# Will this change to a Trainium2 kernel pass its check?

The kernel runs 3 model parts in a row (gptneo, yuan, nllbd) on the 8 cores of one Trainium2 chip. It is written with Tile and Bass and kept as a source tree under src/, which a build step joins into one file. The check builds it, runs it in the instruction-level simulator with the race detector on, and compares the outputs with a reference. The source before the change passes.

## The change

~~~diff
--- a/src/common/layout.py
+++ b/src/common/layout.py
@@ -10,7 +10,7 @@
     "x1": (106 * K, 2 * K, "load", "norm"),
     "xn": (108 * K, 4 * K, "norm", "norm"),
     "h": (112 * K, 4 * K, "norm", "up"),
-    "hid": (116 * K, 2 * K, "up", "down"),
+    **{f"g_hid{m}": (116 * K + 256 * m, 256, "up", "down") for m in range(8)},
     "part": (118 * K, 4 * K, "down", "sum0"),
     **{f"w_{n}": (128 * K + 8 * K * i, 8 * K, "load", "qkv") for i, n in enumerate("qkv")},
     "y0_t": (112 * K, 4 * K, "qkv", "qkv"),
@@ -60,7 +60,7 @@
     "wf3_0": (170 * K, 2 * K, "part", "selfproj"),
     "wf3_1": (172 * K, 2 * K, "part", "selfproj"),
     "wf3_2": (174 * K, 2 * K, "part", "selfproj"),
-    "wf3_3": (158 * K, 2 * K, "ln2", "cross"),
+    "wf3_3": (158 * K, 2 * K, "crossfold", "cross"),
     "wf3_up": (40 * K, 8 * K, "crossout", "mlp"),
     "x_blk": (203 * K, 512, "load", "sum0"),
     "y0_blk": (203 * K + 512, 512, "sum0", "qkv"),
@@ -145,7 +145,7 @@
     "s3_1": (1, 1, "selfmix", "selfmix"),
     "p3_t": (2, 1, "selfmix", "selfmix"),
     "mix3": (3, 1, "selfmix", "selfmix"),
-    "fold_cq": (3, 1, "ln2", "ln2"),
+    "fold_cq": (3, 1, "crossfold", "crossfold"),
     "mem_t0": (0, 1, "memory", "memory"),
     "mem_t1": (1, 1, "memory", "memory"),
     "mem_t2": (2, 1, "memory", "memory"),
--- a/src/common/pipe.py
+++ b/src/common/pipe.py
@@ -1,25 +1,36 @@
 ENGINES = ("dve", "act")
+class Step:
+    def __init__(self, bank, fill, turn, empty, ready, out):
+        self.bank, self.fill, self.turn, self.empty, self.ready, self.out = bank, fill, turn, empty, ready, out
 class Pipe:
     def __init__(self, env, name, sets=2):
         self.env, self.name, self.runs = env, name, 0
         alloc = env.tc.alloc_semaphore
         self.sets = [{e: alloc(f"{name}_{e}{i}") for e in ("pe", *ENGINES)} for i in range(sets)]
-    def run(self, steps, reads, outs, empty_reads=()):
+    def run(self, steps, reads, empty_reads=()):
         nc, sem = self.env.nc, self.sets[self.runs % len(self.sets)]
         self.runs += 1
+        with self.env.tc.tile_critical(name=f"{self.name}{self.runs}", done=self._done(sem, steps, reads, empty_reads)):
+            for step in steps:
+                step.fill().then_inc(sem["pe"], 1)
+            seen = {0: -1, 1: -1}
+            for step in steps:
+                if step.ready > seen[step.turn]:
+                    (nc.scalar if step.turn else nc.vector).wait_ge(sem["pe"], step.ready + 1)
+                    seen[step.turn] = step.ready
+                step.empty().then_inc(sem[ENGINES[step.turn]], 1)
+    @staticmethod
+    def _done(sem, steps, reads, empty_reads):
         done = {(sem["pe"], len(steps)): [t[:] for t in reads]}
-        for turn, e in enumerate(ENGINES):
-            mine = [bank for bank, _, t, _, _ in steps if t == turn]
-            if mine:
-                tiles = {id(t): t for t in (*mine, *outs, *empty_reads)}
-                done[(sem[e], len(mine))] = [t[:] for t in tiles.values()]
-        with self.env.tc.tile_critical(name=f"{self.name}{self.runs}", done=done):
-            for _, fill, _, _, _ in steps:
-                fill().then_inc(sem["pe"], 1)
-            seen = {0: -1, 1: -1}
-            for _, _, turn, empty, ready in steps:
-                if ready > seen[turn]:
-                    (nc.scalar if turn else nc.vector).wait_ge(sem["pe"], ready + 1)
-                    seen[turn] = ready
-                empty().then_inc(sem[ENGINES[turn]], 1)
+        last, count = {}, {0: 0, 1: 0}
+        for step in steps:
+            count[step.turn] += 1
+            for tile in (step.bank, step.out):
+                last[id(tile), step.turn] = tile, count[step.turn]
+        for turn, n in count.items():
+            for tile in empty_reads if n else ():
+                last[id(tile), turn] = tile, n
+        for (_, turn), (tile, n) in last.items():
+            done.setdefault((sem[ENGINES[turn]], n), []).append(tile[:])
+        return done
 
--- a/src/gptneo/down.py
+++ b/src/gptneo/down.py
@@ -1,6 +1,6 @@
 from functools import partial
 from src.common.env import P
-from src.common.pipe import Pipe
+from src.common.pipe import Pipe, Step
 from src.common.turn import copy
 from src.gptneo.config import D, MT
 def run(env, hid):
@@ -9,7 +9,7 @@
     part = env.sbuf("part", [P, D])
     def matmul(n, m):
         w = env.w_down[m // 2][:, m % 2, n * 512 : (n + 1) * 512]
-        return nc.tensor.matmul(banks[n][:], hid[:, m, :], w, start=m == 0, stop=m == MT - 1)
+        return nc.tensor.matmul(banks[n][:], hid[m][:], w, start=m == 0, stop=m == MT - 1)
     def fill(n):
         for m in range(MT - 1 if n == 0 else 0):
             for each in range(4):
@@ -17,7 +17,7 @@
         return matmul(n, MT - 1)
     def empty(n):
         return copy(env, n, part[:, n * 512 : (n + 1) * 512], banks[n][:])
-    steps = [(banks[n], partial(fill, n), n % 2, partial(empty, n), n) for n in range(4)]
-    Pipe(env, "down", 1).run(steps, [*env.w_down, hid], [part])
+    steps = [Step(banks[n], partial(fill, n), n % 2, partial(empty, n), n, part) for n in range(4)]
+    Pipe(env, "down", 1).run(steps, [*env.w_down, *hid])
     return part
 
--- a/src/gptneo/up.py
+++ b/src/gptneo/up.py
@@ -1,11 +1,11 @@
 from functools import partial
 from src.common.env import ACT, P
-from src.common.pipe import Pipe
+from src.common.pipe import Pipe, Step
 from src.gptneo.config import KT, MT
 def run(env, k, h):
     nc = env.nc
     banks = [env.psum(f"up{b}", [P, MT // 2, P]) for b in range(2)]
-    hid = env.sbuf("hid", [P, MT, P])
+    hid = [env.sbuf(f"g_hid{m}", [P, P]) for m in range(MT)]
     bias = k.vecs1["gptneo_b_up"]
     def matmul(m, j):
         return nc.tensor.matmul(
@@ -19,10 +19,9 @@
         return matmul(m, KT - 1)
     def empty(m):
         return nc.scalar.activation(
-            out=hid[:, m, :], in_=banks[m // 4][:, m % 4, :], func=ACT.Gelu_apprx_tanh, bias=bias[:, m : m + 1]
+            out=hid[m][:], in_=banks[m // 4][:, m % 4, :], func=ACT.Gelu_apprx_tanh, bias=bias[:, m : m + 1]
         )
-    order = [(m, 4 * (m // 4) + 3) for m in range(MT)]
-    steps = [(banks[m // 4], partial(fill, m), 1, partial(empty, m), ready) for m, ready in order]
-    Pipe(env, "up", 1).run(steps, [*env.w_up, h], [hid], [k.vecs1.tile])
+    steps = [Step(banks[m // 4], partial(fill, m), 1, partial(empty, m), m // 4 * 4 + 3, hid[m]) for m in range(MT)]
+    Pipe(env, "up", 1).run(steps, [*env.w_up, h], [k.vecs1.tile])
     return hid
 
--- a/src/nllbd/cross.py
+++ b/src/nllbd/cross.py
@@ -2,14 +2,14 @@
 from src.nllbd import attend
 from src.nllbd import fold as folding
 from src.nllbd.config import KT
-def run(env, k, xch, res, mem):
-    w = folding.weights(env, "wf3_3", env.w_att[3], k.gains3["nllbd_g_c"])
+def fold(env, k):
+    env.w_cq3 = folding.weights(env, "wf3_3", env.w_att[3], k.gains3["nllbd_g_c"])
     k.bias_cq = k.stat[:, 47:48]
     row = k.gains3.raw[:, 3 * KT : 4 * KT]
-    add_bias = folding.biases(env, "fold_cq", [(env.w_att[3], 0)], row, k.vecs3["nllbd_b_cq"], k.bias_cq)
+    folding.biases(env, "fold_cq", [(env.w_att[3], 0)], row, k.vecs3["nllbd_b_cq"], k.bias_cq)()
+def run(env, k, xch, res, mem):
     h = attend.normed(env, k, [bank[:] for bank, _ in res], ("c_t0", "c_t1"))
-    add_bias()
-    q = attend.project_t(env, "cq", w, h)
+    q = attend.project_t(env, "cq", env.w_cq3, h)
     q_t = attend.queries(env, k, q, k.bias_cq)
     s = attend.scores(env, k, ("cs_0", "cs_1"), q_t, mem.k_t)
     warm(env, k, "warm_csoft", 4)
--- a/src/nllbd/weights.py
+++ b/src/nllbd/weights.py
@@ -30,10 +30,10 @@
 def second(env, arrived):
     env.stream.hold(arrived)
     env.w_o3.append(_rows_half(env, "w_o", "w_o3", 1))
+    _attention(env, "w_cq")
     outproj.load(env, 1)
 def third(env, arrived):
     env.stream.hold(arrived)
-    _attention(env, "w_cq")
     env.w_co3 = [_rows_half(env, "w_co", "w_co3", half) for half in range(2)]
     env.w_up3 = env.sbuf("w_up3", [P, KT, HID])
     env.stream.load(env.w_up3, _rows(env, "w_up"))
--- a/src/schedule.py
+++ b/src/schedule.py
@@ -33,13 +33,13 @@
             cache.turn(c)
         for c in range(6):
             vals.load(c)
-        warm(env, k, "warm_qkv", 20)
+        warm(env, k, "warm_qkv", 13)
         q = qkv.project(env, k, y0)
         qkv.scale(env, k, q)
         cache.turn(5)
         qkv.turn(env, k, q)
+        qkv.operand(env, k, q)
         cache.turn(6)
-        qkv.operand(env, k, q)
         nllbd_weights.memory(env)
         outproj.load(env, 0)
         for c in (6, 7):
@@ -75,6 +75,7 @@
         nllbd_weights.third(env, heads)
         env.stream.store(env.outs[1][:, 0:1024].rearrange("p (r f) -> p r f", f=128), y1)
         part1 = outproj.partial_sums(env, mix, 1)
+        cross.fold(env, k)
         warm(env, k, "warm_mix", 5)
         selfattn.finish(env, k, res, heads)
         sent1 = outproj.send(xch, part1, 1)
--- a/src/yuan/keys.py
+++ b/src/yuan/keys.py
@@ -1,6 +1,6 @@
 from functools import partial
 from src.common.env import BF16, P
-from src.common.pipe import Pipe
+from src.common.pipe import Pipe, Step
 from src.common.stream import SHORT
 from src.common.turn import copy
 from src.yuan.config import CHUNK, CHUNKS, E, G, SUB, U
@@ -24,8 +24,8 @@
         for i in range(CHUNK):
             n = c * CHUNK + i
             bank = self.env.psum(f"k_t{n % 4}", [P, G, U, SUB], BF16)
-            steps.append((bank, partial(self._fill, bank, c, i), ENGINES[n % 8], partial(self._empty, bank, k_t, n), i))
-        self.pipe.run(steps, [self.raw[c], self.k.ident], [k_t])
+            steps.append(Step(bank, partial(self._fill, bank, c, i), ENGINES[n % 8], partial(self._empty, bank, k_t, n), i, k_t))
+        self.pipe.run(steps, [self.raw[c], self.k.ident])
     def _fill(self, bank, c, i):
         for u in range(U):
             last = self.env.nc.tensor.transpose(bank[:, :, u, :], self.raw[c][:, i, u, :], self.k.ident[:])
--- a/src/yuan/outproj.py
+++ b/src/yuan/outproj.py
@@ -3,7 +3,7 @@
 from src.common.combine import sum_blocks
 from src.common.env import BF16, F32, P
 from src.common.norm import row_stats
-from src.common.pipe import Pipe
+from src.common.pipe import Pipe, Step
 from src.common.turn import copy
 from src.yuan.config import HEADS
 def load(env, half):
@@ -24,8 +24,8 @@
         return last
     def empty(n):
         return copy(env, n, part[:, n * 512 : (n + 1) * 512], banks[n][:])
-    steps = [(banks[n], partial(fill, n), n, partial(empty, n), n) for n in range(2)]
-    Pipe(env, f"yo{half}", 1).run(steps, [mix, w], [part])
+    steps = [Step(banks[n], partial(fill, n), n, partial(empty, n), n, part) for n in range(2)]
+    Pipe(env, f"yo{half}", 1).run(steps, [mix, w])
     return part
 def own_columns(env, y0):
     nc = env.nc
~~~

## Review

The diff edits three rows of src/common/layout.py: hid is split into g_hid0 to g_hid7, and wf3_3 and fold_cq move to a stage named crossfold. Which tiles share their bytes, and where does crossfold stand in the list of stages, in the first 80 lines of that file?

~~~text
$ cat -n src/common/layout.py | sed -n '1,80p'
1	K = 1024
2	STAGES = (
3	    "load", "norm", "up", "down", "keys0", "sum0", "keys1", "qkv", "rope", "keys2", "keys3", "probs", "values", "part", "memory", "sum1",
4	    "ln1", "self", "selfproj", "selfmix", "crossfold", "ln2", "cross", "crossmix", "crossout", "ln3", "mlp", "mlpout", "final",
5	)
6	BUFFERS = {
7	    **{f"g_up{i}": (8 * K * i, 8 * K, "load", "up") for i in range(4)},
8	    **{f"g_down{i}": (32 * K + 8 * K * i, 8 * K, "load", "down") for i in range(4)},
9	    "x0": (104 * K, 2 * K, "load", "norm"),
10	    "x1": (106 * K, 2 * K, "load", "norm"),
11	    "xn": (108 * K, 4 * K, "norm", "norm"),
12	    "h": (112 * K, 4 * K, "norm", "up"),
13	    "hid": (116 * K, 2 * K, "up", "down"),
14	    "part": (118 * K, 4 * K, "down", "sum0"),
15	    **{f"w_{n}": (128 * K + 8 * K * i, 8 * K, "load", "qkv") for i, n in enumerate("qkv")},
16	    "y0_t": (112 * K, 4 * K, "qkv", "qkv"),
17	    "sq_junk": (116 * K, 4 * K, "qkv", "qkv"),
18	    "qk_s": (136 * K, 2 * K, "rope", "keys3"),
19	    "qk_cos": (138 * K, 2 * K, "rope", "keys3"),
20	    "qk_sin": (140 * K, 2 * K, "rope", "keys3"),
21	    "qk_rot": (142 * K, 2 * K, "rope", "keys3"),
22	    **{f"k_raw{i}": (152 * K + 8 * K * i, 8 * K, "load", "keys0") for i in range(3)},
23	    **{f"k_raw{i}": (56 * K - 8 * K * (i - 3), 8 * K, "keys0", "keys1") for i in (3, 4)},
24	    **{f"k_raw{i}": (152 * K + 8 * K * (i - 5), 8 * K, "sum0", "keys3" if i == 7 else "keys2") for i in (5, 6, 7)},
25	    **{f"k_t{i}": (64 * K + 8 * K * i, 8 * K, "keys0" if i < 5 else "keys1" if i < 6 else "keys2", "keys3") for i in range(8)},
26	    "s_t": (112 * K, 1 * K, "probs", "probs"),
27	    "p": (113 * K, 1 * K, "probs", "probs"),
28	    "spread": (148 * K, 4 * K, "rope", "probs"),
29	    "p_blk": (118 * K, 4 * K, "probs", "values"),
30	    "zeros": (205 * K + 544, 1 * K, "load", "final"),
31	    **{f"v_raw{i}": (8 * K * i, 8 * K, "qkv", "values") for i in range(8)},
32	    **{f"w_o_{i}": (128 * K + 4 * K * i, 4 * K, "keys2", "crossout") for i in range(2)},
33	    "mix_t": (125 * K + 512, 512, "values", "crossout"),
34	    "yo_part0": (32 * K, 2 * K, "part", "sum1"),
35	    "yo_part1": (34 * K, 2 * K, "crossfold", "final"),
36	    **{f"w_o3_{i}": (64 * K + 8 * K * i, 8 * K, "values", "selfmix") for i in range(2)},
37	    **{f"w_co3_{i}": (80 * K + 8 * K * i, 8 * K, "part", "crossmix") for i in range(2)},
38	    "w_up3": (96 * K, 8 * K, "part", "mlp"),
39	    "w_down3": (104 * K, 8 * K, "part", "mlp"),
40	    **{f"w_att3_{i}": (136 * K + 2 * K * i, 2 * K, "values", "cross") for i in range(4)},
41	    **{f"w_att3_{i}": (160 * K + 2 * K * (i - 4), 2 * K, "keys3", "ln1") for i in (4, 5)},
42	    "mem": (152 * K, 6 * K, "keys3", "memory"),
43	    "mem_t": (118 * K, 6 * K, "memory", "ln1"),
44	    "kc_t": (124 * K, 768, "self", "cross"),
45	    "vc": (124 * K + 768, 768, "self", "crossmix"),
46	    "rows3": (164 * K, 6 * K, "probs", "final"),
47	    "xn3": (0, 2 * K, "self", "mlp"),
48	    "h3": (2 * K, 2 * K, "self", "mlp"),
49	    "q3_t": (4 * K, 256, "self", "cross"),
50	    "k3_t": (4 * K + 256, 256, "self", "self"),
51	    "v3": (4 * K + 512, 256, "self", "selfmix"),
52	    "mix3": (4 * K + 768, 256, "selfmix", "crossmix"),
53	    "p3": (5 * K, 3 * K, "self", "crossmix"),
54	    "pn3": (8 * K, 1536, "self", "crossmix"),
55	    "pt3": (10 * K, 1536, "selfmix", "crossmix"),
56	    "hid3": (12 * K, 1 * K, "mlp", "mlp"),
57	    "part3": (13 * K, 2 * K, "mlp", "final"),
58	    "blk3": (15 * K, 256, "final", "final"),
59	    "res_b": (16 * K, 2 * K, "mlp", "mlp"),
60	    "wf3_0": (170 * K, 2 * K, "part", "selfproj"),
61	    "wf3_1": (172 * K, 2 * K, "part", "selfproj"),
62	    "wf3_2": (174 * K, 2 * K, "part", "selfproj"),
63	    "wf3_3": (158 * K, 2 * K, "ln2", "cross"),
64	    "wf3_up": (40 * K, 8 * K, "crossout", "mlp"),
65	    "x_blk": (203 * K, 512, "load", "sum0"),
66	    "y0_blk": (203 * K + 512, 512, "sum0", "qkv"),
67	    "y0_own": (203 * K, 512, "qkv", "final"),
68	    "y1_blk0": (204 * K, 288, "sum1", "sum1"),
69	    "y1_blk1": (204 * K + 288, 256, "sum1", "final"),
70	    "v_new": (206 * K + 544, 1 * K, "qkv", "probs"),
71	    "q_bf": (144 * K, 512, "rope", "keys3"),
72	    "q_t": (204 * K + 544, 512, "qkv", "keys3"),
73	    "pv_new": (122 * K, 512, "probs", "values"),
74	    "dot_junk": (144 * K + 512, 512, "rope", "keys3"),
75	    "stat": (205 * K + 32, 256, "load", "final"),
76	    "rx_gptneo_parts": (176 * K, 4 * K, "load", "final"),
77	    "rx_gptneo_y": (180 * K, 4 * K, "load", "final"),
78	    "rx_yuan_parts0": (184 * K, 2 * K, "load", "final"),
79	    "rx_yuan_y0": (186 * K, 2 * K + 192, "load", "final"),
80	    "rx_yuan_parts1": (188 * K + 256, 2 * K, "load", "final"),
~~~

Those lines put wf3_3 at 158 K for 2 K, between mem ending at 158 K and w_att3_4 starting at 160 K; crossfold is line 4, just before ln2; PSUM rows were not shown. The diff changes Pipe.run to take Step objects and drop outs: which lines in src/ construct a Pipe, run one, or name hid, g_hid, fold_cq, crossfold or w_cq?

~~~text
$ grep -rnE 'Pipe\b|pipe\.run|\.run\(steps|\bhid\b|hid3|g_hid|fold_cq|crossfold|w_cq|wf3_3|cross\.|tile_critical' src
src/gptneo/down.py:3:from src.common.pipe import Pipe
src/gptneo/down.py:6:def run(env, hid):
src/gptneo/down.py:12:        return nc.tensor.matmul(banks[n][:], hid[:, m, :], w, start=m == 0, stop=m == MT - 1)
src/gptneo/down.py:21:    Pipe(env, "down", 1).run(steps, [*env.w_down, hid], [part])
src/gptneo/up.py:3:from src.common.pipe import Pipe
src/gptneo/up.py:8:    hid = env.sbuf("hid", [P, MT, P])
src/gptneo/up.py:22:            out=hid[:, m, :], in_=banks[m // 4][:, m % 4, :], func=ACT.Gelu_apprx_tanh, bias=bias[:, m : m + 1]
src/gptneo/up.py:26:    Pipe(env, "up", 1).run(steps, [*env.w_up, h], [hid], [k.vecs1.tile])
src/gptneo/up.py:27:    return hid
src/nllbd/cross.py:6:    w = folding.weights(env, "wf3_3", env.w_att[3], k.gains3["nllbd_g_c"])
src/nllbd/cross.py:9:    add_bias = folding.biases(env, "fold_cq", [(env.w_att[3], 0)], row, k.vecs3["nllbd_b_cq"], k.bias_cq)
src/nllbd/config.py:3:    "nllbd_" + n: (None, ALL) for n in ("w_q", "w_k", "w_v", "w_cq", "w_ck", "w_cv", "w_up")
src/nllbd/config.py:11:ATT = ("w_q", "w_k", "w_v", "w_cq", "w_ck", "w_cv")
src/nllbd/mlp.py:20:    banks = [env.psum(f"hid3_{b}", [P, 2, P]) for b in range(2)]
src/nllbd/mlp.py:21:    hid = env.sbuf("hid3", [P, MT, P])
src/nllbd/mlp.py:34:            out=hid[:, m, :], in0=banks[m // 2][:, m % 2, :], scalar1=bias[:, m : m + 1], scalar2=0.0, op0=ALU.add,
src/nllbd/mlp.py:40:                out[c][:], hid[:, m, :], env.w_down3[:, m, c * 512 : (c + 1) * 512], start=False, stop=m == MT - 1
src/nllbd/weights.py:36:    _attention(env, "w_cq")
src/schedule.py:22:        hid = up.run(env, k, h)
src/schedule.py:23:        part = down.run(env, hid)
src/schedule.py:82:        heads = cross.run(env, k, xch, res, mem)
src/schedule.py:86:        cross.finish(env, k, res, heads)
src/common/pipe.py:2:class Pipe:
src/common/pipe.py:16:        with self.env.tc.tile_critical(name=f"{self.name}{self.runs}", done=done):
src/common/stream.py:14:        with self.tc.tile_critical(name=f"load{self.count}", done={(sem, 16 * len(pairs)): [tile[:]]}):
src/common/stream.py:22:        with self.tc.tile_critical(name=f"small{self.groups}", done={(sem, 16 * len(pairs)): [tile[:]]}):
src/common/layout.py:4:    "ln1", "self", "selfproj", "selfmix", "crossfold", "ln2", "cross", "crossmix", "crossout", "ln3", "mlp", "mlpout", "final",
src/common/layout.py:13:    "hid": (116 * K, 2 * K, "up", "down"),
src/common/layout.py:35:    "yo_part1": (34 * K, 2 * K, "crossfold", "final"),
src/common/layout.py:56:    "hid3": (12 * K, 1 * K, "mlp", "mlp"),
src/common/layout.py:63:    "wf3_3": (158 * K, 2 * K, "ln2", "cross"),
src/common/layout.py:127:    "yo2": (0, 1, "crossfold", "crossfold"),
src/common/layout.py:128:    "yo3": (1, 1, "crossfold", "crossfold"),
src/common/layout.py:148:    "fold_cq": (3, 1, "ln2", "ln2"),
src/common/layout.py:165:    "hid3_0": (2, 1, "mlp", "mlp"),
src/common/layout.py:166:    "hid3_1": (3, 1, "mlp", "mlp"),
src/common/layout.py:173:    "warm_mix": (4, 1, "crossfold", "crossfold"),
src/common/thin.py:7:        with self.env.tc.tile_critical(name=f"{self.name}{self.runs}", done={(self.sem, 1): [t[:] for t in tiles]}):
src/yuan/outproj.py:6:from src.common.pipe import Pipe
src/yuan/outproj.py:28:    Pipe(env, f"yo{half}", 1).run(steps, [mix, w], [part])
(43 lines in all)
~~~

Pipe is used in the shown hits in gptneo/down.py, gptneo/up.py and yuan/outproj.py; the output cut off three hits. fold_cq is bank row line 148, and warm_mix line 173 is also in crossfold, as are yo2 and yo3 at lines 127 and 128. Which PSUM banks do fold_cq and its neighbours hold?

~~~text
$ cat -n src/common/layout.py | sed -n '81,160p'
81	    "rx_yuan_y1": (190 * K + 256, 2 * K, "load", "final"),
82	    "rx_nllbd_self": (192 * K + 256, 2 * K, "load", "final"),
83	    "rx_nllbd_cross": (194 * K + 256, 2 * K, "load", "final"),
84	    "rx_nllbd_parts": (196 * K + 256, 2 * K, "load", "final"),
85	    "rx_nllbd_y": (198 * K + 256, 2 * K, "load", "final"),
86	    "ident": (200 * K + 256, 256, "load", "final"),
87	    "ident_f": (200 * K + 512, 512, "load", "final"),
88	    "ident_8": (205 * K + 288, 256, "load", "final"),
89	    "ones": (201 * K, 256, "load", "final"),
90	    "ones_8": (201 * K + 256, 256, "load", "final"),
91	    "causal": (201 * K + 512, 256, "load", "final"),
92	    "place": (201 * K + 768, 32, "load", "probs"),
93	    "vecs1": (201 * K + 800, 32, "load", "up"),
94	    "vecs3": (201 * K + 832, 64, "load", "final"),
95	    "gains": (202 * K, 192, "load", "final"),
96	    "gains3": (202 * K + 192, 192, "load", "final"),
97	    "trig": (202 * K + 384, 512, "load", "rope"),
98	    "row_down": (122 * K, 512, "load", "sum0"),
99	    "vec_rows1": (122 * K + 512, 256, "load", "load"),
100	    "gains_b": (122 * K + 768, 96, "load", "load"),
101	    "trig_b": (123 * K, 256, "load", "load"),
102	    "vec_rows3": (148 * K, 256, "values", "part"),
103	    "gains3_b": (207 * K + 544, 96, "probs", "ln3"),
104	}
105	BANKS = {
106	    "vec_t1": (2, 1, "load", "load"),
107	    "trig_t": (3, 1, "load", "load"),
108	    "vec_t3": (0, 1, "part", "part"),
109	    "x_t0": (0, 1, "norm", "norm"),
110	    "x_t1": (1, 1, "norm", "norm"),
111	    "up0": (2, 1, "up", "up"),
112	    "up1": (3, 1, "up", "up"),
113	    **{f"down{i}": (4 + i, 1, "down", "down") for i in range(4)},
114	    **{f"k_t{i}": (4 + i, 1, "keys0", "keys3") for i in range(4)},
115	    "y0": (0, 1, "sum0", "sum0"),
116	    "h_t0": (0, 1, "qkv", "qkv"),
117	    "h_t1": (1, 1, "qkv", "qkv"),
118	    "qk": (2, 1, "qkv", "rope"),
119	    "v": (3, 1, "qkv", "keys3"),
120	    "q_t": (0, 1, "rope", "rope"),
121	    "s_t": (0, 1, "keys2", "probs"),
122	    "s": (1, 1, "probs", "probs"),
123	    **{f"p_t{i}": ((4, 5, 6, 7)[i], 1, "probs", "probs") for i in range(4)},
124	    "mix": (3, 1, "values", "part"),
125	    "yo0": (4, 1, "part", "part"),
126	    "yo1": (5, 1, "part", "part"),
127	    "yo2": (0, 1, "crossfold", "crossfold"),
128	    "yo3": (1, 1, "crossfold", "crossfold"),
129	    "mem_t0": (0, 1, "memory", "memory"),
130	    "mem_t1": (1, 1, "memory", "memory"),
131	    "mem_t2": (4, 1, "memory", "memory"),
132	    "kc": (5, 1, "ln2", "cross"),
133	    "vc": (2, 1, "ln2", "cross"),
134	    "y1": (3, 1, "sum1", "sum1"),
135	    "res0": (6, 1, "selfmix", "mlp"),
136	    "res1": (7, 1, "selfmix", "mlp"),
137	    "res2": (5, 1, "selfmix", "mlp"),
138	    "fold_qkv": (2, 1, "ln1", "ln1"),
139	    "x3_t0": (0, 1, "self", "self"),
140	    "x3_t1": (1, 1, "self", "self"),
141	    "q3": (2, 1, "selfproj", "selfproj"),
142	    "k3": (3, 1, "selfproj", "selfproj"),
143	    "v3": (4, 1, "selfproj", "selfproj"),
144	    "s3_0": (0, 1, "selfmix", "selfmix"),
145	    "s3_1": (1, 1, "selfmix", "selfmix"),
146	    "p3_t": (2, 1, "selfmix", "selfmix"),
147	    "mix3": (3, 1, "selfmix", "selfmix"),
148	    "fold_cq": (3, 1, "ln2", "ln2"),
149	    "mem_t0": (0, 1, "memory", "memory"),
150	    "mem_t1": (1, 1, "memory", "memory"),
151	    "mem_t2": (2, 1, "memory", "memory"),
152	    "kc": (6, 1, "ln1", "self"),
153	    "vc": (7, 1, "ln1", "self"),
154	    "c_t0": (2, 1, "cross", "cross"),
155	    "c_t1": (3, 1, "cross", "cross"),
156	    "cq": (4, 1, "cross", "cross"),
157	    "cs_0": (2, 1, "crossmix", "crossmix"),
158	    "cs_1": (3, 1, "crossmix", "crossmix"),
159	    "cp_t": (4, 1, "crossmix", "crossmix"),
160	    "cmix": (0, 1, "crossmix", "crossmix"),
~~~

The grep placed the fold in src/nllbd/cross.py (lines 6 and 9); in src/schedule.py the diff adds cross.fold between outproj.partial_sums and the warm_mix call. Which statements, in which order, surround the three moved calls: cross.fold, qkv.operand and _attention for w_cq through nllbd_weights.second and third?

~~~text
$ cat -n src/schedule.py | sed -n '1,80p'
1	from src.common import consts, exchange
2	from src.common.warm import prepare, warm
3	from src.gptneo import combine, down, prologue, up
4	from src.nllbd import cross, final, memory, mlp, selfattn
5	from src.nllbd import weights as nllbd_weights
6	from src.yuan import keys, outproj, probs, qkv, scores, values
7	def run(env):
8	    with env.tc.manual_schedule(), exchange.Exchange(env) as xch:
9	        k = consts.loads(env)
10	        cache = keys.Keys(env, k)
11	        vals = values.Values(env, k)
12	        prologue.loads(env)
13	        for c in range(3):
14	            cache.load(c)
15	        qkv.loads(env)
16	        consts.own_columns(env, k)
17	        consts.build(env, k)
18	        prepare(env, k)
19	        h = prologue.norm(env, k)
20	        k.vecs1.finish(k)
21	        consts.trig(env, k)
22	        hid = up.run(env, k, h)
23	        part = down.run(env, hid)
24	        for c in (3, 4):
25	            cache.load(c)
26	        parts = combine.send(env, xch, part)
27	        for c in range(3):
28	            cache.turn(c)
29	        for c in (5, 6, 7):
30	            cache.load(c)
31	        y0 = combine.total(env, k, xch, parts)
32	        for c in (3, 4):
33	            cache.turn(c)
34	        for c in range(6):
35	            vals.load(c)
36	        warm(env, k, "warm_qkv", 20)
37	        q = qkv.project(env, k, y0)
38	        qkv.scale(env, k, q)
39	        cache.turn(5)
40	        qkv.turn(env, k, q)
41	        cache.turn(6)
42	        qkv.operand(env, k, q)
43	        nllbd_weights.memory(env)
44	        outproj.load(env, 0)
45	        for c in (6, 7):
46	            vals.load(c)
47	        outproj.own_columns(env, y0)
48	        probs.prepare(env, k)
49	        sc = scores.Scores(env, q, cache)
50	        for c in range(6):
51	            sc.chunk(c)
52	        cache.turn(7)
53	        qkv.new_token(env, k, q)
54	        for c in (6, 7):
55	            sc.chunk(c)
56	        nllbd_weights.first(env)
57	        env.stream.store(env.outs[0][:, :], y0[:].rearrange("p r f -> p (r f)"))
58	        p = probs.run(env, k, q, sc.s_t)
59	        nllbd_weights.small(env, k)
60	        mix = vals.run(p)
61	        part0 = outproj.partial_sums(env, mix, 0)
62	        sent0 = outproj.send(xch, part0, 0)
63	        k.gains3.finish()
64	        selfattn.fold_weights(env, k)
65	        k.vecs3.finish(k)
66	        mem = memory.turn(env, k)
67	        y1, stats = outproj.total(env, k, xch, sent0, 0)
68	        selfattn.fold_biases(env, k)
69	        memory.keys_values(env, k, mem)
70	        warm(env, k, "warm_ln1", 6)
71	        nllbd_weights.second(env, xch.rx["yuan_y0"])
72	        h = selfattn.norm(env, k, y1, stats)
73	        memory.store(env, k, mem)
74	        res, heads = selfattn.run(env, k, xch, y1, h)
75	        nllbd_weights.third(env, heads)
76	        env.stream.store(env.outs[1][:, 0:1024].rearrange("p (r f) -> p r f", f=128), y1)
77	        part1 = outproj.partial_sums(env, mix, 1)
78	        warm(env, k, "warm_mix", 5)
79	        selfattn.finish(env, k, res, heads)
80	        sent1 = outproj.send(xch, part1, 1)
~~~

The schedule before the change shows line 42 qkv.operand after cache.turn(6), and the diff puts the fold between lines 77 and 78; bank 3 holds mix3 in selfmix, fold_cq next and c_t1 in cross. Which code in src/ consumes BUFFERS, BANKS and STAGES?

~~~text
$ grep -rnE 'BUFFERS|BANKS|STAGES|def (sbuf|psum|stage|release|hold|queue|stream|load|store|copy|weights|biases|add_bias|second|third|_attention|warm)\b|tile_pool|\.tile\(|manual_schedule|wait_ge|alloc_semaphore|clear' src
src/nllbd/fold.py:3:def weights(env, name, w, gain):
src/nllbd/fold.py:10:def biases(env, bank, pairs, row, old, new):
src/nllbd/memory.py:27:def store(env, k, mem):
src/nllbd/weights.py:7:def _attention(env, *names):
src/nllbd/weights.py:30:def second(env, arrived):
src/nllbd/weights.py:34:def third(env, arrived):
src/schedule.py:8:    with env.tc.manual_schedule(), exchange.Exchange(env) as xch:
src/common/turn.py:30:def copy(env, turn, out, in_):
src/common/warm.py:6:def warm(env, k, bank, n):
src/common/arena.py:1:from src.common.layout import BANKS, BUFFERS, STAGES
src/common/arena.py:5:    order = {s: i for i, s in enumerate(STAGES)}
src/common/arena.py:6:    rows = [("sbuf", n, *r) for n, r in BUFFERS.items()] + [("psum", n, *r) for n, r in BANKS.items()]
src/common/arena.py:18:    def sbuf(self, name, shape, dtype):
src/common/arena.py:19:        at, size = BUFFERS[name][:2]
src/common/arena.py:24:        return self._sbuf.tile(list(shape), dtype, name=name, tag=name, offset=at)
src/common/arena.py:25:    def psum(self, name, shape, dtype):
src/common/arena.py:26:        bank = BANKS[name][0]
src/common/arena.py:27:        return self._psum.tile(list(shape), dtype, name=name, tag=name, offset=bank * BANK)
src/common/pipe.py:5:        alloc = env.tc.alloc_semaphore
src/common/pipe.py:22:                    (nc.scalar if turn else nc.vector).wait_ge(sem["pe"], ready + 1)
src/common/stream.py:6:        self.sems = [tc.alloc_semaphore(f"stream{i}") for i in range(RING)]
src/common/stream.py:9:    def load(self, tile, src, dst=None, longest=None):
src/common/stream.py:17:    def hold(self, tile):
src/common/stream.py:20:        sem = self.tc.alloc_semaphore(f"small{self.groups}")
src/common/stream.py:25:    def store(self, dst, src):
src/common/layout.py:2:STAGES = (
src/common/layout.py:6:BUFFERS = {
src/common/layout.py:105:BANKS = {
src/common/env.py:22:    def sbuf(self, name, shape, dtype=BF16):
src/common/env.py:24:    def psum(self, name, shape, dtype=F32):
src/common/thin.py:4:        self.sem = env.tc.alloc_semaphore(name)
src/common/exchange.py:2:BUFFERS = {
src/common/exchange.py:21:        self.rx = {n: self.env.sbuf("rx_" + n, s, F32 if n in WORDS else BF16) for n, s in BUFFERS.items()}
src/build.py:158:def load(name):
src/yuan/values.py:11:    def load(self, c):
src/yuan/outproj.py:9:def load(env, half):
src/yuan/keys.py:16:    def load(self, c):
~~~

The hits name src/common/arena.py: line 1 imports BUFFERS, BANKS and STAGES, lines 18 to 27 place tiles by offset and tag. What check does arena.py apply to overlapping rows, and how does it turn eight 256-byte g_hid rows, wf3_3 at crossfold and fold_cq in bank 3 into tiles?

~~~text
$ cat -n src/common/arena.py | sed -n '1,50p'
1	from src.common.layout import BANKS, BUFFERS, STAGES
2	BANK = 2048
3	SIZE = {"float32": 4, "bfloat16": 2}
4	def check():
5	    order = {s: i for i, s in enumerate(STAGES)}
6	    rows = [("sbuf", n, *r) for n, r in BUFFERS.items()] + [("psum", n, *r) for n, r in BANKS.items()]
7	    for i, (kind, name, at, size, first, last) in enumerate(rows):
8	        assert order[first] <= order[last], name
9	        for kind2, name2, at2, size2, first2, last2 in rows[:i]:
10	            bytes_meet = kind == kind2 and at < at2 + size2 and at2 < at + size
11	            lives_meet = order[first] <= order[last2] and order[first2] <= order[last]
12	            assert not (bytes_meet and lives_meet), f"{name} and {name2} share {kind} bytes while both live"
13	class Arena:
14	    def __init__(self, tc, stack):
15	        check()
16	        self._sbuf = stack.enter_context(tc.sbuf_pool(name="arena", bufs=1))
17	        self._psum = stack.enter_context(tc.psum_pool(name="banks", bufs=1))
18	    def sbuf(self, name, shape, dtype):
19	        at, size = BUFFERS[name][:2]
20	        need = SIZE[dtype.name] if hasattr(dtype, "name") else 4
21	        for n in shape[1:]:
22	            need *= n
23	        assert need <= size, f"{name} needs {need} bytes, the plan has {size}"
24	        return self._sbuf.tile(list(shape), dtype, name=name, tag=name, offset=at)
25	    def psum(self, name, shape, dtype):
26	        bank = BANKS[name][0]
27	        return self._psum.tile(list(shape), dtype, name=name, tag=name, offset=bank * BANK)
~~~

arena.py lines 9 to 12 refuse rows that share bytes while both live; g_hid keeps 116 K to 118 K, its names differ from hid3 on layout line 56, and wf3_3 and fold_cq meet no printed row of crossfold. The waits from _done remain: which lines of lib/concourse define tile_critical, its done counts and the clearing of those semaphores?

~~~text
$ grep -rnE 'tile_critical|\bdone\b.*(sem|dict|count|items)|critical.*(clear|sem|done)|done_|sem_clear|clear_sem' lib/concourse
(library or docs, not printed)
~~~

The hits in lib/concourse/tile_rust.pyi put the declaration of tile_critical at line 849 and its done argument at line 854. How do a tile and a count in done order a later access, and who clears the semaphore?

~~~text
$ cat -n lib/concourse/tile_rust.pyi | sed -n '847,926p'
(library or docs, not printed)
~~~

The stub lines 849 to 855 give only the signature; they show neither the order that done makes nor the clearing, which stays open for docs/. Stage order lets fold_cq follow mix3 in bank 3, and the program order is still to be read: which lines under src/nllbd allocate and read mix3, fill w_att, hold the stream, or write stat column 47?

~~~text
$ grep -rnE 'w_att|mix3|fold_cq|heads|_attention|ATT|stat\[|hold|wf3_|^def |add_bias|folding\.|banks? =' src/nllbd
src/nllbd/selfattn.py:5:def fold_weights(env, k):
src/nllbd/selfattn.py:7:    env.w_qkv3 = [fold.weights(env, f"wf3_{i}", env.w_att[i], gain) for i in range(3)]
src/nllbd/selfattn.py:8:def fold_biases(env, k):
src/nllbd/selfattn.py:10:    k.bias_qkv = k.stat[:, 52:55]
src/nllbd/selfattn.py:11:    fold.biases(env, "fold_qkv", [(w, 0) for w in env.w_att[0:3]], row, k.vecs3.tile[:, 0:3], k.bias_qkv)()
src/nllbd/selfattn.py:12:def norm(env, k, y1, stats):
src/nllbd/selfattn.py:15:def run(env, k, xch, y1, h):
src/nllbd/selfattn.py:36:    mixed = attend.mix(env, k, "mix3", p_t, v, k.bias_qkv[:, 2:3])
src/nllbd/selfattn.py:38:def finish(env, k, res, heads):
src/nllbd/selfattn.py:39:    attend.add_output(env, k, res, heads, env.w_o3, k.rows3[:, 0, :])
src/nllbd/cross.py:5:def run(env, k, xch, res, mem):
src/nllbd/cross.py:6:    w = folding.weights(env, "wf3_3", env.w_att[3], k.gains3["nllbd_g_c"])
src/nllbd/cross.py:7:    k.bias_cq = k.stat[:, 47:48]
src/nllbd/cross.py:9:    add_bias = folding.biases(env, "fold_cq", [(env.w_att[3], 0)], row, k.vecs3["nllbd_b_cq"], k.bias_cq)
src/nllbd/cross.py:11:    add_bias()
src/nllbd/cross.py:19:def finish(env, k, res, heads):
src/nllbd/cross.py:20:    attend.add_output(env, k, res, heads, env.w_co3, k.rows3[:, 1, :])
src/nllbd/config.py:11:ATT = ("w_q", "w_k", "w_v", "w_cq", "w_ck", "w_cv")
src/nllbd/final.py:3:def run(env, k, xch, parts):
src/nllbd/mlp.py:6:def fold(env, k):
src/nllbd/mlp.py:7:    env.w_upf3 = env.sbuf("wf3_up", [P, KT, HID])
src/nllbd/mlp.py:9:        folding.rows(env, env.w_upf3, env.w_up3, k.gains3["nllbd_g_m"], j)
src/nllbd/mlp.py:10:    k.bias_up = k.stat[:, 48:52]
src/nllbd/mlp.py:12:    folding.biases(env, "fold_up", [(env.w_up3, m * P) for m in range(MT)], row, k.vecs3["nllbd_b_up"], k.bias_up)()
src/nllbd/mlp.py:13:def norm(env, k, res):
src/nllbd/mlp.py:15:def run(env, k, res, h):
src/nllbd/mlp.py:20:    banks = [env.psum(f"hid3_{b}", [P, 2, P]) for b in range(2)]
src/nllbd/fold.py:3:def weights(env, name, w, gain):
src/nllbd/fold.py:8:def rows(env, out, w, gain, j):
src/nllbd/fold.py:10:def biases(env, bank, pairs, row, old, new):
src/nllbd/memory.py:6:def turn(env, k):
src/nllbd/memory.py:10:        bank = env.psum(f"mem_t{r}", [P, KT, P], BF16)
src/nllbd/memory.py:16:def keys_values(env, k, mem):
src/nllbd/memory.py:20:        nc.tensor.matmul(mem.kc[:], env.w_att[4][:, j, :], mem.turned[:, j, :], start=j == 0, stop=j == KT - 1)
src/nllbd/memory.py:24:                mem.vc[:, r, :], mem.turned[:, j, r * P : (r + 1) * P], env.w_att[5][:, j, :],
src/nllbd/memory.py:27:def store(env, k, mem):
src/nllbd/weights.py:4:from src.nllbd.config import ATT, D, GAINS, HID, KT, MT, RT, VECS
src/nllbd/weights.py:5:def _rows(env, name):
src/nllbd/weights.py:7:def _attention(env, *names):
src/nllbd/weights.py:9:        i = ATT.index(name)
(64 lines in all)
~~~

Line 36 of selfattn.py has mix3 in run, before the fold; line 9 of weights.py indexes ATT by name; bias_cq is stat column 47, with 48 to 51 and 52 to 54 taken at mlp.py line 10 and selfattn.py line 10. Does another line of src/ write stat column 47 between the earlier fold and the reading of bias_cq?

~~~text
$ grep -rnE '\bstat\b|bias_cq|gains3\.raw|w_att\[|env\.w_att|"wf3_3"' src
src/gptneo/prologue.py:21:    stats = layer_stats(env, k.stat, chunks, EPS)
src/nllbd/selfattn.py:7:    env.w_qkv3 = [fold.weights(env, f"wf3_{i}", env.w_att[i], gain) for i in range(3)]
src/nllbd/selfattn.py:9:    row = k.gains3.raw[:, KT : 2 * KT]
src/nllbd/selfattn.py:10:    k.bias_qkv = k.stat[:, 52:55]
src/nllbd/selfattn.py:11:    fold.biases(env, "fold_qkv", [(w, 0) for w in env.w_att[0:3]], row, k.vecs3.tile[:, 0:3], k.bias_qkv)()
src/nllbd/cross.py:6:    w = folding.weights(env, "wf3_3", env.w_att[3], k.gains3["nllbd_g_c"])
src/nllbd/cross.py:7:    k.bias_cq = k.stat[:, 47:48]
src/nllbd/cross.py:8:    row = k.gains3.raw[:, 3 * KT : 4 * KT]
src/nllbd/cross.py:9:    add_bias = folding.biases(env, "fold_cq", [(env.w_att[3], 0)], row, k.vecs3["nllbd_b_cq"], k.bias_cq)
src/nllbd/cross.py:13:    q_t = attend.queries(env, k, q, k.bias_cq)
src/nllbd/mlp.py:10:    k.bias_up = k.stat[:, 48:52]
src/nllbd/mlp.py:11:    row = k.gains3.raw[:, 5 * KT : 6 * KT]
src/nllbd/memory.py:20:        nc.tensor.matmul(mem.kc[:], env.w_att[4][:, j, :], mem.turned[:, j, :], start=j == 0, stop=j == KT - 1)
src/nllbd/memory.py:24:                mem.vc[:, r, :], mem.turned[:, j, r * P : (r + 1) * P], env.w_att[5][:, j, :],
src/nllbd/weights.py:10:        env.stream.load(env.w_att[i], _rows(env, name))
src/nllbd/weights.py:23:    env.w_att = [env.sbuf(f"w_att3_{i}", [P, KT, P]) for i in range(len(ATT))]
src/nllbd/attend.py:7:    stats = layer_stats(env, k.stat, chunks, EPS) if parts is None else finish_stats(env, k.stat, parts, EPS)
src/nllbd/attend.py:35:    stat = lambda at, head: k.stat[:, at + head : at + head + 1]
src/nllbd/attend.py:39:        minus_max(env, stat(34, head), s[head][:])
src/nllbd/attend.py:40:        exp_row(env, p[:, head, :], s[head][:], stat(34, head), stat(36, head))
src/nllbd/attend.py:44:        nc.vector.reciprocal(out=stat(40, head), in_=stat(36, head))
src/nllbd/attend.py:46:            out=pn[:, head, :], in0=p[:, head, :], scalar1=stat(40, head), scalar2=None, op0=ALU.mult
src/common/norm.py:3:def inverse_root(env, stat, x):
src/common/norm.py:4:    env.nc.gpsimd.tensor_tensor(out=x, in0=x, in1=stat[:, 63:64], op=ALU.pow)
src/common/norm.py:7:def layer_stats(env, stat, chunks, eps):
src/common/norm.py:9:    parts = stat[:, 0 : 6 * n].rearrange("p (n s) -> p n s", s=6)
src/common/norm.py:12:    return finish_stats(env, stat, parts, eps)
src/common/norm.py:13:def finish_stats(env, stat, parts, eps):
src/common/norm.py:15:    nc.vector.bn_aggr(out=stat[:, 24:26], in_=parts)
src/common/norm.py:16:    mean, rstd, shift = stat[:, 24:25], stat[:, 26:27], stat[:, 27:28]
src/common/norm.py:17:    nc.vector.tensor_scalar(out=rstd, in0=stat[:, 25:26], scalar1=eps, scalar2=None, op0=ALU.add)
src/common/norm.py:18:    inverse_root(env, stat, rstd)
src/common/norm.py:33:def rms_scale(env, stat, junk, x, width, eps, factor):
src/common/norm.py:35:    total, rstd, scaled = stat[:, 28:29], stat[:, 29:30], stat[:, 30:31]
src/common/norm.py:38:    inverse_root(env, stat, rstd)
src/common/consts.py:53:    k.stat = env.sbuf("stat", [P, 64], F32)
src/common/consts.py:54:    nc.vector.memset(k.stat[:, 63:64], -0.5)
src/common/layout.py:63:    "wf3_3": (158 * K, 2 * K, "ln2", "cross"),
src/common/layout.py:75:    "stat": (205 * K + 32, 256, "load", "final"),
src/yuan/probs.py:17:    nc, stat = env.nc, k.stat
(45 lines in all)
~~~

In the printed hits the other columns written are 0 to 30 in norm.py, those counted by head from 34, 36 and 40 in attend.py, 48 to 54 and 63, so none there is 47; five of the 45 lines were cut. The done rule is open still: which lines of docs/ say how a count in done orders later users and how its semaphore is cleared?

~~~text
$ grep -rnE 'done=|`done`|tile_critical.*(done|semaphore|clear)|(clear|reset).*(done|critical)' docs
(library or docs, not printed)
~~~

The hits in 02-tile.md at lines 118 to 160 describe done: the instructions of a body get no waits on each other from Tile, values count from entry, and a tile under several keys needs all of them. Do the lines from 118 allow several counts of one semaphore, and who clears it? The qkv.operand body stays unread, so that move remains open.

~~~text
$ cat -n docs/trainium-docs/programming-models/02-tile.md | sed -n '118,166p'
(library or docs, not printed)
~~~

Those lines take the listed values from a section's entry, let sections share a semaphore, and mention that Tile resets a listed one in loops; the example uses two semaphores, and several counts of one semaphore are not shown refused. Still open are the body of qkv.operand and the rest of fold.py. Does the changed kernel pass the check?

## Verdict

1. The change splits hid into eight tiles, releases each bank and output of a Pipe at its own last count on each engine, folds wf3_3 and fold_cq earlier, loads w_cq earlier and moves qkv.operand before cache.turn(6).
2. Placement: g_hid keeps 116 K to 118 K, and its names avoid hid3 (layout line 56). wf3_3 at 158 K lies between mem and w_att3_4. In bank 3, mix3 ends in selfmix and c_t1 starts in cross; yo2, yo3 and warm_mix use banks 0, 1 and 4. The assert of arena.py lines 9 to 12 should hold.
3. Counts, the heaviest risk: previously a bank and out waited for an engine's full count. Now up0 waits for 4 ACT increments, up1 for 8 and g_hid m for m + 1, each the increment of its last emptying step. k_t and part carry a key for each engine that writes them. The Tile page takes the listed values from a section's entry and lets sections share a semaphore. Several counts of one semaphore are likely accepted.
4. Fold: stat column 47 meets none of the printed writes. w_att is indexed by ATT. gains3.finish and vecs3.finish (schedule lines 63, 65) precede the fold. The w_cq load follows second's hold at line 71, which precedes the fold, so no cycle is seen.
5. Open: the bodies of qkv.operand and folding.biases were not read. Tile likely orders their accesses, so both weigh little.

Forecast: passes.

## The check

~~~text
tile_stack_gptneo_yuan_nllbd.py: 36 modules, 1331 lines
Relative error of output 0 in the simulator: 2.730e-03
Relative error of output 1 in the simulator: 4.047e-03
Relative error of output 2 in the simulator: 6.751e-03
1 passed
~~~

## What the pass rests on

The changed kernel passed, with relative errors of 2.730e-03, 4.047e-03 and 6.751e-03, so all three outputs stayed near the reference. The schedule line 26 gives part, which down fills in two turns, to combine.send. What reads part in src/gptneo/combine.py?

~~~text
$ cat -n src/gptneo/combine.py | sed -n '1,45p'
1	from src.common.combine import sum_blocks
2	from src.common.env import P
3	def send(env, xch, part):
4	    return xch.scatter("gptneo_parts", part[:])
5	def total(env, k, xch, parts):
6	    acc = env.psum("y0", [P, 2 * P])
7	    sum_blocks(env, k, acc[:], [parts[:, r, :] for r in range(8)], extra=k.x_blk[:], row=k.row_down[:])
8	    blk = env.sbuf("y0_blk", [P, 2 * P])
9	    env.nc.vector.tensor_copy(out=blk[:], in_=acc[:])
10	    return xch.gather("gptneo_y", blk[:])
~~~

The pass alone does not isolate what safety rests on; the counts of _done are tried next, where the diff stores a tile's latest count by overwriting last. Which single line of src/common/pipe.py keeps the last rather than the first count of a tile?

~~~text
$ cat -n src/common/pipe.py | sed -n '1,36p'
1	ENGINES = ("dve", "act")
2	class Step:
3	    def __init__(self, bank, fill, turn, empty, ready, out):
4	        self.bank, self.fill, self.turn, self.empty, self.ready, self.out = bank, fill, turn, empty, ready, out
5	class Pipe:
6	    def __init__(self, env, name, sets=2):
7	        self.env, self.name, self.runs = env, name, 0
8	        alloc = env.tc.alloc_semaphore
9	        self.sets = [{e: alloc(f"{name}_{e}{i}") for e in ("pe", *ENGINES)} for i in range(sets)]
10	    def run(self, steps, reads, empty_reads=()):
11	        nc, sem = self.env.nc, self.sets[self.runs % len(self.sets)]
12	        self.runs += 1
13	        with self.env.tc.tile_critical(name=f"{self.name}{self.runs}", done=self._done(sem, steps, reads, empty_reads)):
14	            for step in steps:
15	                step.fill().then_inc(sem["pe"], 1)
16	            seen = {0: -1, 1: -1}
17	            for step in steps:
18	                if step.ready > seen[step.turn]:
19	                    (nc.scalar if step.turn else nc.vector).wait_ge(sem["pe"], step.ready + 1)
20	                    seen[step.turn] = step.ready
21	                step.empty().then_inc(sem[ENGINES[step.turn]], 1)
22	    @staticmethod
23	    def _done(sem, steps, reads, empty_reads):
24	        done = {(sem["pe"], len(steps)): [t[:] for t in reads]}
25	        last, count = {}, {0: 0, 1: 0}
26	        for step in steps:
27	            count[step.turn] += 1
28	            for tile in (step.bank, step.out):
29	                last[id(tile), step.turn] = tile, count[step.turn]
30	        for turn, n in count.items():
31	            for tile in empty_reads if n else ():
32	                last[id(tile), turn] = tile, n
33	        for (_, turn), (tile, n) in last.items():
34	            done.setdefault((sem[ENGINES[turn]], n), []).append(tile[:])
35	        return done
~~~

Line 29 of pipe.py keeps the latest count of each tile and turn; line 4 of combine.py passes the whole of part to xch.scatter as gptneo_parts, and its engine was not printed. The patch keeps the first count instead. Will the scatter of part, or another early user of a shared tile, then be reported as unordered?

Line 29 of src/common/pipe.py overwrites the entry of a tile, so a tile that several steps write is finished only at its last count on each engine. In down, part is written twice by each of the two turns, so its counts are 2 and 2. With setdefault both become 1, while the banks of the second steps still list count 2. The scatter of part in combine.send may then start before the second copies are ordered ahead of it, and the race detector should report a data race.

~~~diff
--- a/src/common/pipe.py
+++ b/src/common/pipe.py
@@ -26,7 +26,7 @@
         for step in steps:
             count[step.turn] += 1
             for tile in (step.bank, step.out):
-                last[id(tile), step.turn] = tile, count[step.turn]
+                last.setdefault((id(tile), step.turn), (tile, count[step.turn]))
         for turn, n in count.items():
             for tile in empty_reads if n else ():
                 last[id(tile), turn] = tile, n
~~~

Data race: the build should succeed, and the race detector should stop the run with RaceCondition, likely on part between the second copies of down and the scatter that reads it in combine.send.

~~~text
tile_stack_gptneo_yuan_nllbd.py: 36 modules, 1331 lines
E   concourse.bass_interp.WorkerRaceCondition: Worker process crashed during simulation: 3 (exit code 1), 6 (exit code 1), 7 (exit code 1), 8 (exit code 1)
E   Worker 3 raised bass_rust.RaceCondition: Single-core race (core 2)
E   READ(part_481) without proper synchronization with prior op WRITE(part_481) which is DVE instruction #28, but this READ is only synchronized with DVE instructions through #27.
E   Prior Instruction I-521 : DVE TensorCopy wait:S[down_pe0]>=3 out=[dt.bfloat16@part_481_set+1024:[[2048, 128], [1, 512]]] in=[dt.float32@down2_479_set:[[512, 128], [1, 512]]]  update:S[down_dve0]++1 layer=timed_kernel
E   Current Instruction I-545 :  PL RemoteDMABroadcastHostgenTriggerAnt wait:S[monotonic_255]>=R[Pool_monotonic_255_cnt] out=[dt.bfloat16@rx_gptneo_parts_102_set:[[2048, 128], [1, 2048]]] in=[dt.bfloat16@part_481_set:[[2048, 128], [1, 2048]]] contiguous_bytes=512 remote_sem=109 remote_sem_name=collective_0_88 local_sem_update=SyncUpdate(sync_type='semaphore', id=152, ant_name='DMAHOSTGEN1_88', update_mode='sem-add-imm', update_value=16, update_reg=None) src_stride_d=512 src_stride_i=262144 src_stride_j=0 dst_stride_s=512 dst_stride_i=262144 dst_stride_j=0 dim_i=128 dim_j=1 dst_shared=False cce=0 cce_dtype=0 replica_group_size=8 port_peer_only=False  layer=timed_kernel
E   Prior WRITE AP: PhysicalAccessPattern(ap=[[2048, 128], [1, 512]], offset=1024, dtype=dt.bfloat16, dynamic_ap_info=None, memref='part_481', memsetref='part_481_set', shape_register=None, bass_ap=None)
E   Current READ AP: PhysicalAccessPattern(ap=[[2048, 128], [1, 256]], offset=1024, dtype=dt.bfloat16, dynamic_ap_info=None, memref='part_481', memsetref='part_481_set', shape_register=None, bass_ap=None)
E   Shadow view of prior WRITE:341
E   Shadow view of current READ:507
E   Prior Instruction Traceback:
E     File "test_sim_stack_gptneo_yuan_nllbd.py", line 1161, in test_tile_stack_gptneo_yuan_nllbd
E       _rtest()
E     File "test_sim_stack_gptneo_yuan_nllbd.py", line 867, in test_tile_stack_gptneo_yuan_nllbd
E       _ret = tile_stack_gptneo_yuan_nllbd_kernel(tc, ins, outs)
E     File "src/main.py:10, in tile_stack_gptneo_yuan_nllbd_kernel
E       schedule__run(env)
E     File "src/schedule.py:23, in schedule__run
E       part = gptneo_down__run(env, hid)
E     File "src/gptneo/down.py:21, in gptneo_down__run
E       common_pipe__Pipe(env, "down", 1).run(steps, [*env.w_down, *hid])
E     File "src/common/pipe.py:21, in run
E       step.empty().then_inc(sem[common_pipe__ENGINES[step.turn]], 1)
E     File "src/gptneo/down.py:19, in empty
E       return common_turn__copy(env, n, part[:, n * 512 : (n + 1) * 512], banks[n][:])
E     File "src/common/turn.py:33, in common_turn__copy
E       return env.nc.vector.tensor_copy(out=out, in_=in_)
E   Current Instruction Traceback:
E     File "test_sim_stack_gptneo_yuan_nllbd.py", line 1161, in test_tile_stack_gptneo_yuan_nllbd
E       _rtest()
E     File "test_sim_stack_gptneo_yuan_nllbd.py", line 867, in test_tile_stack_gptneo_yuan_nllbd
E       _ret = tile_stack_gptneo_yuan_nllbd_kernel(tc, ins, outs)
E     File "src/main.py:10, in tile_stack_gptneo_yuan_nllbd_kernel
E       schedule__run(env)
E     File "src/schedule.py:26, in schedule__run
E       parts = gptneo_combine__send(env, xch, part)
E     File "src/gptneo/combine.py:4, in gptneo_combine__send
E       return xch.scatter("gptneo_parts", part[:])
E     File "src/common/exchange.py:38, in scatter
E       return self._send(name, src, rearrange=common_exchange__SCATTER)
E     File "src/common/exchange.py:32, in _send
...
E     File "concourse/bass.py", line 830, in remote_dma_broadcast_einops
E   caused by RuntimeError: in instruction I-545: OpDebugInfo(OpDebugInfoData { op_name: None, tensorizer_id: None, filename: Some("tile_stack_gptneo_yuan_nllbd.py"), lineno: Some(386), bass_funcname: Some("common_exchange__Exchange._send"), kernel_name: Some("test_tile_stack_gptneo_yuan_nllbd:timed_kernel"), 
E   (The other workers' errors are in this exception's `raised`, and on stderr.)
1 failed
~~~

## Why

In the changed src/common/pipe.py, `_done` lists each bank and output tile at the count of its last emptying step on each engine that runs such steps for it. src/gptneo/down.py gives part two copies on each of two engines, so both counts are 2, as before the change. The broken run listed the first count instead. Its RaceCondition named the second DVE copy into part (#28) and the scatter of combine.py that reads part, synchronized with DVE only through #27. This bears out the DVE count of part; the runs do not isolate the other counts, the earlier fold, the w_cq load or the moved qkv.operand.

In these runs, down's part listed at its first copy's count on each engine raced with its scatter, while listed at its last copy's count it held.

Read before the verdict: src/common/layout.py:1-80, src/common/layout.py:81-160, src/schedule.py:1-80, src/common/arena.py:1-50, lib/concourse/tile_rust.pyi:847-926, docs/trainium-docs/programming-models/02-tile.md:118-166.
